# Will this change to a Trainium2 kernel pass its check?

The kernel runs 3 model parts in a row (granite350, mixerl, yuan) on the 8 cores of one Trainium2 chip. It is written with Tile and Bass and kept as a source tree under src/, which a build step joins into one file. The check builds it, runs it in the instruction-level simulator with the race detector on, and compares the outputs with a reference. The source before the change passes.

## The change

~~~diff
--- a/src/order.py
+++ b/src/order.py
@@ -30,7 +30,7 @@
     ("add", 5), ("gate", 6), ("gscale", 6), ("gscale", 7), ("hid", 6), ("gate", 7), ("yscale",), ("hid", 7), ("ygate", 0), ("yrow",), ("ygate", 1),
     ("yact", 0), ("yact", 1), ("yhid", 0), ("ygate", 2), ("yact", 2), ("yhid", 1), ("ygate", 3), ("yact", 3), ("yhid", 2), ("ygate", 4), ("yact", 4),
     ("yhid", 3), ("ygate", 5), ("yact", 5), ("yhid", 4), ("hturn", 6), ("yhid", 5), ("down", 6), ("hturn", 7), ("dsend", 6), ("down", 7),
-    ("dsend", 7), ("ydn", 0, 0), ("ydn", 0, 1), ("ydn", 1, 0), ("ydn", 1, 1), ("add", 6), ("add", 7), ("home", 2), ("yadd", 0, 0), ("show", 0),
-    ("show", 1), ("yadd", 0, 1), ("yadd", 1, 0), ("yadd", 1, 1), ("show", 2), ("show", 3), ("show", 4),
+    ("dsend", 7), ("ydn", 0, 0), ("ydn", 0, 1), ("ydn", 1, 0), ("ydn", 1, 1), ("add", 6), ("add", 7), ("home", 2), ("yadd", 0, 0), ("yhome", 0, 0), ("show", 0),
+    ("show", 1), ("yadd", 0, 1), ("yhome", 0, 1), ("yadd", 1, 0), ("yhome", 1, 0), ("yadd", 1, 1), ("yhome", 1, 1), ("show", 2), ("show", 3), ("show", 4),
 ]
 
--- a/src/outputs.py
+++ b/src/outputs.py
@@ -1,5 +1,4 @@
 from src.common import home
-from src.common.exchange import PIECE
 from src.granite350.plan import OUT
 def kept(k):
     return k.t.g_yall0, k.t.g_yall1, k.t.g_yall2
@@ -12,14 +11,18 @@
         sends += [(left["y1", i], slots(m.m_yall[:, i]), m.m_y[:, i], k.y1_in) for i in range(3)]
     home.send(k, sends)
     return at
+def send_last(k, i, h, at, left):
+    home.send(k, [(left["y2", i, h], (k.t.y_yall0, k.t.y_yall1)[i][:, h], k.t.y_y[:, i, h], k.y2_in[i])])
+    return at
+SENDS = 15
 def show(k, g, at, left):
     inc = k.nc.gpsimd.sem_inc
     if g > 2:
-        k.nc.gpsimd.wait_ge(k.y2_in[g - 3], 2 * PIECE)
+        home.landed(k, [(k.y2_in[g - 3], 2)], SENDS if g == 4 else 0)
         inc(k.shown[f"y_yall{g - 3}"], 1)
         return at
     a, b = OUT[g]
-    home.landed(k, [(k.y0_in[g], b - a), *([(k.y1_in, 3)] if g == 1 else [])], 11 if g == 2 else 0)
+    home.landed(k, [(k.y0_in[g], b - a), *([(k.y1_in, 3)] if g == 1 else [])], 0)
     inc(k.shown[f"g_yall{g}"], 1)
     if g == 1:
         inc(k.shown["m_yall"], 1)
--- a/src/schedule.py
+++ b/src/schedule.py
@@ -4,7 +4,7 @@
 from src.mixerl import channels, finish as mixer_finish, norm, plan as mixer_plan, prepare as mixer_prepare, tokens
 from src.yuan import down, fold, gate, plan as yuan_plan
 STEPS = {
-    "consts": consts.emit, "clear": consts.clear, "home": outputs.send, "show": outputs.show,
+    "consts": consts.emit, "clear": consts.clear, "home": outputs.send, "yhome": outputs.send_last, "show": outputs.show,
     "prepare": prepare.fold, "others": prepare.others, "squares": scales.squares, "scales": scales.scales,
     "turn": front.turn, "project": front.project, "rotate": front.rotate, "split": front.split,
     "peak": attend.peak, "row": attend.row, "score": attend.score, "value": attend.value, "norm": attend.norm, "mix": attend.mix,
--- a/src/yuan/down.py
+++ b/src/yuan/down.py
@@ -1,4 +1,4 @@
-from src.common import banks, exchange, parts, stream
+from src.common import banks, parts, stream
 from src.common.isa import A, P
 from src.yuan.config import BLOCKS
 def down(k, i, h, at, left):
@@ -25,8 +25,7 @@
     (pe, act, dve, pool), bank = parts.collect(k, "y", q, at, left)
     nc.vector.wait_ge(k.pe, pe)
     nc.vector.tensor_tensor(out=m.y_y[:, i, h], in0=k.banks[bank][:, 0:P], in1=m.m_y[:, i], op=A.add).then_inc(k.dve, 1)
-    banks.give(left, bank, (k.dve, dve + 1))
-    nc.gpsimd.wait_ge(k.dve, dve + 1)
-    exchange.gather(k, (m.y_yall0, m.y_yall1)[i][:, h], m.y_y[:, i, h], k.y2_in[i])
+    left["y2", i, h] = (k.dve, dve + 1)
+    banks.give(left, bank, left["y2", i, h])
     return pe, act, dve + 1, pool
 
~~~

## Review

The diff moves the last sends from exchange.gather in src/yuan/down.py to home.send in src/outputs.py and replaces a plain wait with home.landed. From those calls in the diff: how do send and landed in src/common/home.py raise, wait on and count semaphores?

~~~text
$ cat -n src/common/home.py | sed -n '1,60p'
1	from concourse.replica_groups import get_cc_xor_peer_info
2	from src.common.isa import CORES
3	ARMS = 128
4	ENGINES = (16, 16, 16, 16, 8, 8, 8, 8)
5	TOTAL = sum(ENGINES)
6	def send(k, sends):
7	    g = k.nc.gpsimd
8	    for arm in g.switch_core_id(n=ARMS):
9	        rank = arm.logical % CORES
10	        home = get_cc_xor_peer_info(arm.logical, rank)
11	        assert home.peer_dma_mask.bit_count() == ENGINES[rank]
12	        for ready, slots, block, landed in sends:
13	            g.wait_ge(*ready)
14	            g.remote_dma(slots[:, rank], block, landed, k.posted, home.peer_pid, home.peer_routing_id, home.peer_dma_mask)
15	def landed(k, waits, posts):
16	    g = k.nc.gpsimd
17	    for arm in g.switch_core_id(n=ARMS):
18	        rank = arm.logical % CORES
19	        for sem, count in waits if rank == 0 else ():
20	            g.wait_ge(sem, count * TOTAL)
21	        if posts:
22	            g.wait_ge(k.posted, posts * ENGINES[rank])
~~~

Lines 6-22 answer it: each send waits on ready, then posts a remote_dma to slots[:, rank]; landed waits count * TOTAL on rank 0, and posts * ENGINES[rank] on k.posted on every arm. From the hunk in src/outputs.py: what do the ready, slot and count arguments of the other sends look like?

~~~text
$ cat -n src/outputs.py | sed -n '1,60p'
1	from src.common import home
2	from src.common.exchange import PIECE
3	from src.granite350.plan import OUT
4	def kept(k):
5	    return k.t.g_yall0, k.t.g_yall1, k.t.g_yall2
6	def send(k, g, at, left):
7	    m = k.t
8	    a, b = OUT[g]
9	    slots = lambda x: x.rearrange("p (r d) -> p r d", r=8)
10	    sends = [(left["y0", t], slots(kept(k)[g][:, t - a]), m.g_y[:, t], k.y0_in[g]) for t in range(a, b)]
11	    if g == 1:
12	        sends += [(left["y1", i], slots(m.m_yall[:, i]), m.m_y[:, i], k.y1_in) for i in range(3)]
13	    home.send(k, sends)
14	    return at
15	def show(k, g, at, left):
16	    inc = k.nc.gpsimd.sem_inc
17	    if g > 2:
18	        k.nc.gpsimd.wait_ge(k.y2_in[g - 3], 2 * PIECE)
19	        inc(k.shown[f"y_yall{g - 3}"], 1)
20	        return at
21	    a, b = OUT[g]
22	    home.landed(k, [(k.y0_in[g], b - a), *([(k.y1_in, 3)] if g == 1 else [])], 11 if g == 2 else 0)
23	    inc(k.shown[f"g_yall{g}"], 1)
24	    if g == 1:
25	        inc(k.shown["m_yall"], 1)
26	    return at
27	def store(k, outs):
28	    tiles = lambda out: out.rearrange("(t p) d -> p t d", p=128)
29	    for out, (a, b), x in ((outs[0], OUT[0], kept(k)[0]), (outs[0], OUT[1], kept(k)[1]), (outs[1], (0, 3), k.t.m_yall), (outs[0], OUT[2], kept(k)[2])):
30	        k.nc.sync.dma_start(out=tiles(out)[:, a:b], in_=x[:])
31	    for i, (queue, x) in enumerate(((k.nc.scalar, k.t.y_yall0), (k.nc.sync, k.t.y_yall1))):
32	        queue.dma_start(out=outs[2][i * 128 : i * 128 + 128], in_=x[:].rearrange("p h r d -> p (h r d)"))
~~~

Lines 10-12 show sends of four entries each (ready, slots, block, landed), whose slots src/common/home.py:14 indexes by rank, and lines 30-32 store g_yall, m_yall and y_yall with no test of rank there. Named in the diff: y_yall, g_yall, y_y and m_yall. Where is each placed, cleared, shown and read over src?

~~~text
$ grep -rnE 'y_yall|g_yall|m_yall|y_y\b|y2_in|\bshown\b|def clear' src
src/main.py:13:        done = {(sem, 1): [tensors.pop(name)] for name, sem in k.shown.items()}
src/outputs.py:5:    return k.t.g_yall0, k.t.g_yall1, k.t.g_yall2
src/outputs.py:12:        sends += [(left["y1", i], slots(m.m_yall[:, i]), m.m_y[:, i], k.y1_in) for i in range(3)]
src/outputs.py:18:        k.nc.gpsimd.wait_ge(k.y2_in[g - 3], 2 * PIECE)
src/outputs.py:19:        inc(k.shown[f"y_yall{g - 3}"], 1)
src/outputs.py:23:    inc(k.shown[f"g_yall{g}"], 1)
src/outputs.py:25:        inc(k.shown["m_yall"], 1)
src/outputs.py:29:    for out, (a, b), x in ((outs[0], OUT[0], kept(k)[0]), (outs[0], OUT[1], kept(k)[1]), (outs[1], (0, 3), k.t.m_yall), (outs[0], OUT[2], kept(k)[2])):
src/outputs.py:31:    for i, (queue, x) in enumerate(((k.nc.scalar, k.t.y_yall0), (k.nc.sync, k.t.y_yall1))):
src/common/kit.py:14:    k.y0_in, k.y2_in = ([nc.alloc_semaphore(f"{n}{i}") for i in range(c)] for n, c in (("y0_in", 3), ("y2_in", 2)))
src/common/kit.py:17:    k.shown = {n: tc.alloc_semaphore(f"shown {n}", fresh=True) for n in ("g_yall0", "g_yall1", "g_yall2", "m_yall", "y_yall0", "y_yall1")}
src/common/arena.py:11:    "m_bs": ((3, 6), F32), "m_bg": ((3, 8, 6), F32), "g_yall0": ((3, 1024), BF), "g_yall1": ((2, 1024), BF), "g_yall2": ((3, 1024), BF), "m_yall": ((3, 1024), BF),
src/common/arena.py:38:YUAN_OUT = {"y_yall0": ((2, 8, 128), BF), "y_yall1": ((2, 8, 128), BF), "y_y": ((2, 2, 128), BF)}
src/common/consts.py:26:def clear(k, i, at, left):
src/common/consts.py:27:    k.nc.vector.memset((k.t.g_yall0, k.t.g_yall1, k.t.g_yall2, k.t.m_yall)[i][:], 0.0).then_inc(k.dve, 1)
src/yuan/down.py:27:    nc.vector.tensor_tensor(out=m.y_y[:, i, h], in0=k.banks[bank][:, 0:P], in1=m.m_y[:, i], op=A.add).then_inc(k.dve, 1)
src/yuan/down.py:30:    exchange.gather(k, (m.y_yall0, m.y_yall1)[i][:, h], m.y_y[:, i, h], k.y2_in[i])
~~~

The complete list over src shows that clear at src/common/consts.py:27 fills g_yall0 to 2 and m_yall; no printed line clears y_yall0 or y_yall1, declared at src/common/arena.py:38. How does the arena place YUAN_OUT, and who lies in the same bytes before it?

~~~text
$ cat -n src/common/arena.py | sed -n '1,80p'
1	from types import SimpleNamespace
2	from src.common.isa import BANK, BF, F32, P
3	CONSTS = {
4	    "ident": ((128,), BF), "mask": ((128,), BF), "mask_t": ((2, 128), BF), "ones": ((128,), F32), "neg": ((128,), F32),
5	    "half": ((8,), F32), "onesb": ((128,), BF), "negb": ((128,), BF), "rows": ((128,), BF), "cols": ((45,), F32), "colb": ((16,), BF),
6	}
7	GRANITE_W = {"g_wo": ((8, 128), BF), "g_wgu": ((8, 512), BF), "g_wd": ((2, 1024), BF)}
8	MIXER_W = {"m_wtu": ((3, 512), BF), "m_wtd": ((4, 384), BF), "m_wup": ((8, 512), BF), "m_wdn": ((4, 1024), BF), "m_row": ((3, 128), BF), "m_vec": ((3, 128), BF)}
9	YUAN_W = {"y_w": ((8, 1376), BF), "y_wd": ((6, 2048), BF), "y_stage": ((3, 1376), BF), "y_fold": ((2, 344), F32), "y_dg": ((2, 128), BF)}
10	KEPT = {
11	    "m_bs": ((3, 6), F32), "m_bg": ((3, 8, 6), F32), "g_yall0": ((3, 1024), BF), "g_yall1": ((2, 1024), BF), "g_yall2": ((3, 1024), BF), "m_yall": ((3, 1024), BF),
12	    "g_y": ((8, 128), BF), "m_y": ((3, 128), BF), "g_part": ((3, 1024), BF), "g_parts": ((3, 8, 128), BF),
13	}
14	GRANITE_FRONT = {
15	    "g_x": ((8, 1024), BF), "g_wqkv": ((8, 256), BF), "g_gain": ((8,), BF), "g_ga": ((8,), F32), "g_cs": ((8, 2, 32), BF), "g_rstd": ((8,), F32), "g_xt": ((3, 8, 128), BF), "g_ss": ((8,), F32), "g_csr": ((3, 2, 32), F32), "g_t1": ((3, 2, 32), F32), "g_t2": ((3, 2, 32), F32),
16	    "g_qk": ((3, 192), BF), "g_q": ((8, 2, 128), BF), "g_k": ((1024,), BF), "g_v": ((8, 66), BF), "g_nmx": ((2, 2), F32),
17	    "g_nm": ((2,), BF), "g_p": ((8, 2, 128), BF), "g_rs": ((2,), F32), "g_mixn": ((128,), BF),
18	}
19	GRANITE_FFN = {
20	    "g_xs": ((8, 128), BF), "g_mix": ((8, 128), BF), "g_mixg": ((3, 8, 128), BF), "g_x1n": ((8, 128), F32), "g_x1b": ((2, 128), BF),
21	    "g_junk1": ((8, 128), BF), "g_x1": ((8, 65), F32), "g_x1g": ((3, 8, 65), F32), "g_hr": ((8,), F32), "g_cc": ((8,), F32),
22	    "g_th": ((256,), F32), "g_tmp": ((256,), F32), "g_hid": ((2, 256), BF), "g_hidt": ((2, 128), BF),
23	}
24	JUNK = {"y_w": YUAN_W["y_w"], "g_junk": ((1024,), BF)}
25	MIXER = {
26	    "m_h2g": ((8, 210), F32), "m_h": ((3, 128), F32), "m_hb": ((3, 128), BF), "m_u": ((4, 128), BF), "m_mv": ((3, 2), F32), "m_rs": ((3,), F32), "m_sh": ((3,), F32),
27	    "m_x2": ((3, 128), F32), "m_xb": ((3, 128), BF), "m_h2t": ((210,), F32), "m_hid": ((4, 384), BF), "m_srow": ((512,), BF), "m_bcol": ((4,), F32),
28	    "m_rh": ((2, 3), BF), "m_nm": ((3,), BF), "m_nrow": ((384,), BF), "m_rows": ((384,), F32), "m_junk": ((2, 128), BF), "y_t": ((130,), F32), "y_g": ((8, 130), F32),
29	    "m_parts": ((3, 8, 128), BF),
30	}
31	MIXER_PART = {"m_part": ((3, 1024), BF)}
32	MIXER_PRE = {"m_h2g": MIXER["m_h2g"], "m_pre": ((2, 384), F32)}
33	YUAN = {
34	    "y_hr": ((2,), F32), "y_r": ((2,), F32), "y_rh": ((2, 2), BF), "y_rows": ((256,), F32), "y_gh": ((3, 256), F32), "y_th": ((3, 256), F32),
35	    "y_hid": ((6, 256), BF),
36	}
37	YUAN_PARTS = {"y_part": ((4, 1024), BF), "y_parts": ((4, 8, 128), BF)}
38	YUAN_OUT = {"y_yall0": ((2, 8, 128), BF), "y_yall1": ((2, 8, 128), BF), "y_y": ((2, 2, 128), BF)}
39	LAYOUT = [
40	    ("consts", CONSTS, None), ("granite_w", GRANITE_W, None), ("mixer_w", MIXER_W, None), ("yuan_w", YUAN_W, None), ("kept", KEPT, None),
41	    ("junk", JUNK, "yuan_w"), ("front", GRANITE_FRONT, None), ("ffn", GRANITE_FFN, None), ("mixer", MIXER, "front"), ("mixer_part", MIXER_PART, "front"), ("mixer_pre", MIXER_PRE, "front"), ("yuan", {**MIXER, **YUAN}, "front"), ("yuan_out", YUAN_OUT, "front"),
42	    ("yuan_parts", YUAN_PARTS, "mixer_w"),
43	]
44	SIZE = {BF: 2, F32: 4}
45	def bytes_of(shape, dtype):
46	    n = SIZE[dtype]
47	    for d in shape:
48	        n *= d
49	    return (n + 31) // 32 * 32
50	def offsets():
51	    base, end, out = {}, 0, {}
52	    for region, tensors, on in LAYOUT:
53	        at = base[region] = end if on is None else base[on]
54	        for name, (shape, dtype) in tensors.items():
55	            out[name] = at
56	            at += bytes_of(shape, dtype)
57	        end = max(end, at)
58	    return out, end
59	def slab_of(nc):
60	    return nc.sbuf_tensor("slab", [P, offsets()[1] // 4], F32)
61	def open_slab(nc):
62	    table, size = offsets()
63	    start = nc.sbuf_base - size
64	    assert start % 32 == 0
65	    return SimpleNamespace(
66	        **{name: nc.alloc_sbuf_tensor_at(name, [P, *shape], dtype, offset=start + table[name])
67	           for name, (shape, dtype) in {name: x for _, tensors, _ in LAYOUT for name, x in tensors.items()}.items()})
68	def open_banks(nc):
69	    return [nc.alloc_psum_tensor(f"bank{i}", [P, BANK], F32) for i in range(8)]
~~~

src/outputs.py:31-32 stores y_yall on both queues, and src/main.py:13 ties each shown semaphore to a tensor. How does src/main.py run the steps and wait before the stores?

~~~text
$ cat -n src/main.py | sed -n '1,60p'
1	from src import outputs, schedule
2	from src.common import arena, exchange, kit
3	from src.granite350 import plan as granite_plan
4	from src.mixerl import plan as mixer_plan
5	from src.yuan import plan as yuan_plan
6	def input_shard_spec():
7	    return {**granite_plan.SPEC, **mixer_plan.SPEC, **yuan_plan.SPEC}
8	def tile_stack_granite350_mixerl_yuan_kernel(tc, ins, outs):
9	    nc = tc.nc
10	    with arena.slab_of(nc):
11	        k = kit.open_kit(tc, ins)
12	        tensors = {name: x[:] for name, x in vars(k.t).items()}
13	        done = {(sem, 1): [tensors.pop(name)] for name, sem in k.shown.items()}
14	        done[k.end, 5] = [*tensors.values(), *(b[:] for b in k.banks)]
15	        with tc.tile_critical(name="layers", done=done):
16	            schedule.run(k)
17	            nc.gpsimd.wait_ge(k.sent, k.sends * exchange.PIECE)
18	            nc.gpsimd.wait_ge(k.told, k.credits * exchange.CREDIT)
19	            for engine in (nc.tensor, nc.scalar, nc.vector, nc.gpsimd, nc.sync):
20	                engine.drain().then_inc(k.end, 1)
21	        outputs.store(k, outs)
~~~

Lines 38 and 41 of src/common/arena.py put y_yall at the base of front, shared with m_h2g, m_h and m_part. Hazards: an unfilled y_yall read by store off rank 0; reuse of bytes; posts count on k.posted; queue order. What did exchange.gather guard, count and wait on, in src/common/exchange.py?

~~~text
$ cat -n src/common/exchange.py | sed -n '1,70p'
1	PIECE, CREDIT = 16, 16
2	def gather(k, out, mine, landed, pattern="R p f -> S p R f", **sizes):
3	    sent = k.nc.gpsimd.remote_dma_broadcast_einops(out, mine, remote_sem=landed, local_sem=k.sent, repeat=pattern, sizes=sizes or None)
4	    assert sent.ins.remote_sem_inc() == PIECE
5	    k.sends += 1
6	def scatter(k, out, mine, landed):
7	    sent = k.nc.gpsimd.remote_dma_broadcast_einops(out, mine, remote_sem=landed, local_sem=k.sent, rearrange="R p (S f) -> S p R f")
8	    assert sent.ins.remote_sem_inc() == PIECE
9	    k.sends += 1
10	def credit(k, sem):
11	    given = k.nc.gpsimd.remote_sem_update_broadcast(remote_sem=sem, local_sem=k.told)
12	    assert given.ins.remote_sem_inc() == CREDIT
13	    k.credits += 1
~~~

exchange.gather broadcasts with repeat pattern R to S, likely filling y_yall on every core; its lines 2-5 hold no wait of their own, so readiness stood in down.py. Off rank 0 nothing printed now writes y_yall. From alloc_sbuf_tensor_at in arena.py line 66: what do the docs say of reading unwritten or overlaid SBUF?

~~~text
$ grep -rnE '[Uu]ninit|[Uu]nwritten|never written|stale|another tensor|[Pp]oison|[Ll]ast writ' docs
(library or docs, not printed)
~~~

Those docs lines did not decide it. Since the bytes under y_yall had earlier tenants, do the library sources track initialized bytes or a live tensor of each SBUF byte?

~~~text
$ grep -rnE '[Uu]ninit|unwritten|overlaid|potentially conflicting|never been written|not been written|last wrote|last writer|owner of|memory_owner|bad_read|NonInit' lib/concourse
(library or docs, not printed)
~~~

The grep pointed to lib/concourse/bass_interp_rust.pyi:453-465, a switch for uninitialized reads that is on by default and names another tensor's bytes as well. From that result: what exactly does the switch cover, and are there exceptions for DMA reads of SBUF?

~~~text
$ cat -n lib/concourse/bass_interp_rust.pyi | sed -n '436,490p'
(library or docs, not printed)
~~~

Line 27 of src/common/consts.py clears four named tensors. From that and the missing fill of y_yall: which memsets and fills does src hold, which steps call clear, and where are k.posted, m_h2g and m_part named?

~~~text
$ grep -rnE 'memset|iota|"clear"|posted|m_h2g|m_part\b|getattr|vars\(' src
src/main.py:12:        tensors = {name: x[:] for name, x in vars(k.t).items()}
src/schedule.py:7:    "consts": consts.emit, "clear": consts.clear, "home": outputs.send, "show": outputs.show,
src/common/parts.py:7:    part, parts = getattr(k.t, f"{ring}_part"), getattr(k.t, f"{ring}_parts")
src/common/kit.py:7:    k.sent, k.told, k.posted = (nc.alloc_semaphore(n) for n in ("sent", "told", "posted"))
src/common/arena.py:26:    "m_h2g": ((8, 210), F32), "m_h": ((3, 128), F32), "m_hb": ((3, 128), BF), "m_u": ((4, 128), BF), "m_mv": ((3, 2), F32), "m_rs": ((3,), F32), "m_sh": ((3,), F32),
src/common/arena.py:31:MIXER_PART = {"m_part": ((3, 1024), BF)}
src/common/arena.py:32:MIXER_PRE = {"m_h2g": MIXER["m_h2g"], "m_pre": ((2, 384), F32)}
src/common/home.py:14:            g.remote_dma(slots[:, rank], block, landed, k.posted, home.peer_pid, home.peer_routing_id, home.peer_dma_mask)
src/common/home.py:22:            g.wait_ge(k.posted, posts * ENGINES[rank])
src/common/consts.py:6:    nc.vector.memset(t.half[:], -0.5).then_inc(k.dve, 1)
src/common/consts.py:7:    nc.vector.memset(t.ones[:], 1.0).then_inc(k.dve, 1)
src/common/consts.py:8:    nc.vector.memset(t.neg[:], FAR).then_inc(k.dve, 1)
src/common/consts.py:19:    nc.vector.memset(t.g_k[64:128, :], 0.0).then_inc(k.dve, 1)
src/common/consts.py:20:    nc.vector.memset(t.g_q[64:128], 0.0).then_inc(k.dve, 1)
src/common/consts.py:22:    nc.vector.memset(t.g_k[64:65, :], 1.0).then_inc(k.dve, 1)
src/common/consts.py:23:    nc.vector.memset(t.g_v[:, :, 64:65], 1.0).then_inc(k.dve, 1)
src/common/consts.py:27:    k.nc.vector.memset((k.t.g_yall0, k.t.g_yall1, k.t.g_yall2, k.t.m_yall)[i][:], 0.0).then_inc(k.dve, 1)
src/order.py:2:    ("consts",), ("turn", 0, 0), ("squares", 0), ("scales", 0), ("clear", 0), ("clear", 1), ("clear", 2), ("prepare",), ("turn", 1, 1), ("clear", 3),
src/build.py:6:module's names by string (globals(), getattr on a module), assignments to another module's names.
src/build.py:52:            if ours and (n not in self.tree.body or getattr(n, "level", 0)):
src/build.py:85:        at = f"{path_of(self.name)}:{getattr(n, 'lineno', 0)}"
src/build.py:116:            outer = [*a.defaults, *filter(None, a.kw_defaults), *getattr(n, "decorator_list", ())]
src/build.py:117:            outer += [x for x in (*(y.annotation for y in args), getattr(n, "returns", None)) if x]
src/mixerl/tokens.py:62:    exchange.gather(k, m.m_h2g[:], m.m_h2t[:], k.h2_in)
src/mixerl/channels.py:28:        nc.tensor.matmul(b, lhsT=m.m_wup[:, r, j * P : j * P + P], rhs=m.m_h2g[:, r, 0:192].bitcast(BF), start=r == 0, stop=False)
src/mixerl/channels.py:35:        nc.vector.bn_aggr(out=m.m_mv[:, i], in_=m.m_h2g[:, :, 192 + 6 * i : 198 + 6 * i]).then_inc(k.dve, 1)
~~~

The comment at lib/concourse/bass_interp_rust.pyi:461-463 says that by default a read of unwritten bytes, or of bytes last written through another tensor, raises, and that the switch is off where a run does not test its data values; it names no DMA exception. The src grep shows memsets with no y_yall, and clear at src/order.py:2. From STEPS in the diff: how does src/schedule.py run each step and use left?

~~~text
$ cat -n src/schedule.py | sed -n '1,60p'
1	from src import order, outputs
2	from src.common import consts, stream
3	from src.granite350 import attend, ffn, finish as granite_finish, front, output, plan as granite_plan, prepare, scales
4	from src.mixerl import channels, finish as mixer_finish, norm, plan as mixer_plan, prepare as mixer_prepare, tokens
5	from src.yuan import down, fold, gate, plan as yuan_plan
6	STEPS = {
7	    "consts": consts.emit, "clear": consts.clear, "home": outputs.send, "show": outputs.show,
8	    "prepare": prepare.fold, "others": prepare.others, "squares": scales.squares, "scales": scales.scales,
9	    "turn": front.turn, "project": front.project, "rotate": front.rotate, "split": front.split,
10	    "peak": attend.peak, "row": attend.row, "score": attend.score, "value": attend.value, "norm": attend.norm, "mix": attend.mix,
11	    "send": output.send_mix, "resid": output.residual, "rturn": output.turn,
12	    "gscale": ffn.scales, "gate": ffn.gate, "hid": ffn.hidden, "hturn": ffn.turn, "down": ffn.down, "dsend": ffn.send_parts, "add": granite_finish.add,
13	    "mvec": mixer_prepare.spread, "mstat": norm.stats, "mcenter": norm.center, "mscale": norm.scale, "mup": tokens.up, "mdn": tokens.down,
14	    "mout": tokens.hand_out, "mprep": channels.prepare, "mdev": channels.deviations, "mrow": channels.rows, "mcup": channels.up, "mcor": channels.correct,
15	    "mbias": channels.add_bias, "mcdn": channels.down,
16	    "madd": mixer_finish.add, "mhand": mixer_finish.hand_over,
17	    "diag": fold.diagonals, "fold": fold.fold, "yscale": gate.scales, "yrow": gate.rows, "ygate": gate.gate, "yact": gate.activate, "yhid": gate.hidden,
18	    "ydn": down.down, "yadd": down.add,
19	}
20	def load(k):
21	    gates = lambda *blocks: yuan_plan.gates(k, blocks)
22	    tokens, up, down = mixer_plan.loads(k)
23	    stream.start(k, granite_plan.loads(k))
24	    stream.start(k, mixer_plan.first(k))
25	    bursts = [[*granite_plan.later(k), *tokens], [*up, *gates(0)], [*down, *gates(1, 2)], gates(3, 4, 5, 6, 7), yuan_plan.downs(k)]
26	    exchanges = k.x1_in[2], k.stat_in[2], k.h2_in, k.yt_in
27	    stream.trickle(k, [*bursts[0], *(x for landed, burst in zip(exchanges, bursts[1:]) for x in (stream.until(landed), *burst))])
28	def run(k):
29	    load(k)
30	    left = {"free": tuple((b, (k.pe, 0)) for b in range(8))}
31	    left["junk"], left["rotation"] = (k.act, 0), (k.dve, 0)
32	    at = (0, 0, 0, 0)
33	    for what, *args in order.ORDER:
34	        at = STEPS[what](k, *args, at, left)
~~~

Whether the posts count of 15 fits depends on the send groups, so from OUT in src/outputs.py: what are the group bounds, which order lines call home and show, and where are the left keys y0 and y1 set?

~~~text
$ grep -rnE 'OUT = |OUT: |"home"|"show"|left\["y[012]"|check_uninit' src
src/outputs.py:10:    sends = [(left["y0", t], slots(kept(k)[g][:, t - a]), m.g_y[:, t], k.y0_in[g]) for t in range(a, b)]
src/outputs.py:12:        sends += [(left["y1", i], slots(m.m_yall[:, i]), m.m_y[:, i], k.y1_in) for i in range(3)]
src/schedule.py:7:    "consts": consts.emit, "clear": consts.clear, "home": outputs.send, "show": outputs.show,
src/common/arena.py:38:YUAN_OUT = {"y_yall0": ((2, 8, 128), BF), "y_yall1": ((2, 8, 128), BF), "y_y": ((2, 2, 128), BF)}
src/common/arena.py:39:LAYOUT = [
src/order.py:18:    ("mstat", 2), ("fold", 0, 0, 0), ("mix", 5), ("mprep", 3), ("send", 5), ("home", 0), ("peak", 6, 2), ("peak", 6, 3), ("fold", 0, 1, 1),
src/order.py:29:    ("madd", 1), ("fold", 6, 0, 0), ("mhand", 1), ("madd", 2), ("fold", 6, 1, 0), ("diag", 7), ("home", 1), ("fold", 7, 0, 1), ("fold", 7, 1, 1),
src/order.py:33:    ("dsend", 7), ("ydn", 0, 0), ("ydn", 0, 1), ("ydn", 1, 0), ("ydn", 1, 1), ("add", 6), ("add", 7), ("home", 2), ("yadd", 0, 0), ("show", 0),
src/order.py:34:    ("show", 1), ("yadd", 0, 1), ("yadd", 1, 0), ("yadd", 1, 1), ("show", 2), ("show", 3), ("show", 4),
src/granite350/plan.py:9:OUT = [(0, 3), (3, 5), (5, 8)]
src/granite350/finish.py:9:    left["y0", t] = (k.dve, dve + 1)
src/granite350/finish.py:10:    banks.give(left, bank, left["y0", t])
src/mixerl/norm.py:7:    nc.vector.wait_ge(*left["y0", i])
src/mixerl/finish.py:9:    left["y1", i] = (k.dve, dve + 1)
src/mixerl/finish.py:10:    banks.give(left, bank, left["y1", i])
src/mixerl/finish.py:17:    nc.tensor.wait_ge(*left["y1", i])
src/mixerl/finish.py:19:    nc.scalar.wait_ge(*left["y1", i])
~~~

OUT spans 3 + 2 + 3 = 8 sends, y1 adds 3, y2 adds 4, so SENDS = 15 fits k.posted, and each y2 wait follows its yadd. The lines show no fill for y_yall off rank 0. Open: the race detector's view of older front tenants. Does the check stop on the store's read of y_yall?

## Verdict

1. The change replaces exchange.gather of y_y with home.send, followed by home.landed. 2. Before, gather ran with pattern "R p f -> S p R f" (exchange.py:2-3), likely filling y_yall on every core, and show waited for 2 * PIECE on every core. Now home.py:9-14 likely delivers to rank 0 of each group, and home.py:19-20 waits on arrivals on rank 0 alone. 3. Counts: rank 0 waits 2 * TOTAL for two h sends from eight ranks; posts are 8 + 3 + 4 = 15. Both fit. 4. Order: the new order places each yhome right after its yadd, and the DVE count stored in left["y2", i, h] is the one home.py:13 waits for. No cycle appears. 5. Reuse of bytes: y_yall0, y_yall1 and y_y lie at the base of front (arena.py:38, 41), over g_x, m_h2g, m_h and m_part. Their last accesses were not all read, so a race there stays open, weighed as unlikely because the send still follows yadd. 6. Deciding risk: outputs.py:31-32 stores both y_yall tiles with no rank test. consts.py:27 clears g_yall0-2 and m_yall, not y_yall, and the grep over src for memset shows no fill of y_yall. Off rank 0 those bytes are unwritten or another tensor's, such as m_part. bass_interp_rust.pyi:461-465 raises on that by default. The store likely fails as a bad read.

Forecast: bad read.

## The check

~~~text
tile_stack_granite350_mixerl_yuan.py: 38 modules, 1290 lines
E   concourse.bass_interp.WorkerFailure: Worker process crashed during simulation: 2 (exit code 1), 4 (exit code 1), 5 (exit code 1), 6 (exit code 1), 7 (exit code 1), 8 (exit code 1)
E   Worker 2 raised RuntimeError: Attempt to read data for sbuf tensor timed_kernel/y_yall0_194 (id: 107) accessed memory that's potentially conflicting with
E     - timed_kernel/m_part_185 (debug: Some(OpDebugInfo(OpDebugInfoData { op_name: None, tensorizer_id: None, filename: Some("tile_stack_granite350_mixerl_yuan.py"), lineno: Some(1245), bass_funcname: Some("common_arena__open_slab"), kernel_name: Some("test_tile_stack_granite350_mixerl_yuan:timed_kernel"), 
E    [len(self.mem_ids) = 111]
E   caused by RuntimeError: in instruction I-9382: OpDebugInfo(OpDebugInfoData { op_name: None, tensorizer_id: None, filename: Some("tile_stack_granite350_mixerl_yuan.py"), lineno: Some(129), bass_funcname: Some("outputs__store"), kernel_name: Some("test_tile_stack_granite350_mixerl_yuan:timed_kernel"), 
E   (The other workers' errors are in this exception's `raised`, and on stderr.)
1 failed
~~~

## Finding the cause

Worker 2 stopped at outputs.store because it read y_yall0 where m_part was last written. A fill must follow m_part's last use and precede any remote write. From the clear step at src/common/consts.py:27: what does it wait for, and what counts does it return?

~~~text
$ cat -n src/common/consts.py | sed -n '1,40p'
1	from src.common.isa import A
2	FAR = -(2.0**100)
3	def emit(k, at, left):
4	    nc, t = k.nc, k.t
5	    pe, act, dve, pool = at
6	    nc.vector.memset(t.half[:], -0.5).then_inc(k.dve, 1)
7	    nc.vector.memset(t.ones[:], 1.0).then_inc(k.dve, 1)
8	    nc.vector.memset(t.neg[:], FAR).then_inc(k.dve, 1)
9	    nc.vector.wait_ge(k.dve, dve + 2)
10	    nc.vector.tensor_copy(t.onesb[:], t.ones[:]).then_inc(k.dve, 1)
11	    nc.vector.wait_ge(k.dve, dve + 3)
12	    nc.vector.tensor_copy(t.negb[:], t.neg[:]).then_inc(k.dve, 1)
13	    nc.gpsimd.wait_ge(k.dve, dve + 4)
14	    nc.gpsimd.affine_select(out=t.ident[:], in_=t.onesb[:], pattern=[[-1, 128]], compare_op=A.is_equal, fill=0.0, base=0, channel_multiplier=1).then_inc(k.pool, 1)
15	    nc.gpsimd.wait_ge(k.dve, dve + 5)
16	    nc.gpsimd.affine_select(out=t.mask[:], in_=t.negb[:], pattern=[[1, 128]], compare_op=A.is_gt, fill=0.0, base=0, channel_multiplier=-1).then_inc(k.pool, 1)
17	    for h in range(2):
18	        nc.gpsimd.affine_select(out=t.mask_t[:, h], in_=t.negb[:], pattern=[[-1, 128]], compare_op=A.is_gt, fill=0.0, base=0, channel_multiplier=1).then_inc(k.pool, 1)
19	    nc.vector.memset(t.g_k[64:128, :], 0.0).then_inc(k.dve, 1)
20	    nc.vector.memset(t.g_q[64:128], 0.0).then_inc(k.dve, 1)
21	    nc.vector.wait_ge(k.dve, dve + 6)
22	    nc.vector.memset(t.g_k[64:65, :], 1.0).then_inc(k.dve, 1)
23	    nc.vector.memset(t.g_v[:, :, 64:65], 1.0).then_inc(k.dve, 1)
24	    left["ident"], left["masks"], left["operands"] = (k.pool, pool + 1), (k.pool, pool + 4), (k.dve, dve + 9)
25	    return pe, act, dve + 9, pool + 4
26	def clear(k, i, at, left):
27	    k.nc.vector.memset((k.t.g_yall0, k.t.g_yall1, k.t.g_yall2, k.t.m_yall)[i][:], 0.0).then_inc(k.dve, 1)
28	    k.nc.gpsimd.wait_ge(k.dve, at[2] + 1)
29	    return at[0], at[1], at[2] + 1, at[3]
~~~

From src/common/arena.py:31, 38 and 41, m_part lies under y_yall, so its sends must have been read before a fill. From the yscale and yrow steps named in src/schedule.py:17: which engine waits on the yuan token exchange in gate.py, and when do vector instructions follow it?

~~~text
$ cat -n src/yuan/gate.py | sed -n '1,70p'
1	from src.common import banks, exchange, pe as group, rms
2	from src.common.isa import A, BF, F, P, X
3	from src.yuan.config import BLOCKS, EPS, HIDDEN, TILES, TOKENS
4	def scales(k, at, left):
5	    nc, m = k.nc, k.t
6	    sums = m.y_g[:, :, P : P + TILES].rearrange("p r i -> p i r")
7	    pe, act, dve, pool = rms.scale(k, at, sums, m.y_hr[:], 4 * EPS, (k.yt_in, exchange.PIECE))
8	    nc.vector.wait_ge(k.pool, pool)
9	    nc.vector.tensor_copy(m.y_rh[:, 0], m.y_hr[:]).then_inc(k.dve, 1)
10	    nc.vector.wait_ge(k.dve, dve + 1)
11	    nc.vector.tensor_tensor(out=m.y_rh[:, 1], in0=m.y_hr[:], in1=m.y_rh[:, 0], op=A.subtract).then_inc(k.dve, 1)
12	    nc.vector.tensor_scalar(out=m.y_r[:], in0=m.y_hr[:], scalar1=2.0, scalar2=None, op0=A.mult).then_inc(k.dve, 1)
13	    left["y halves"], left["y scales"] = (k.dve, dve + 2), (k.dve, dve + 3)
14	    return pe, act, dve + 3, pool
15	def rows(k, at, left):
16	    nc, m = k.nc, k.t
17	    pe, act, dve, pool = at
18	    bank = banks.take(k, left)
19	    b = k.banks[bank]
20	    nc.tensor.wait_ge(*left["y halves"])
21	    group.spread(nc, b, [[m.y_rh[:, q, i : i + 1] for q in range(2)] for i in range(TILES)], m.ident).then_inc(k.pe, 1)
22	    nc.scalar.wait_ge(k.pe, pe + 1)
23	    nc.scalar.copy(m.y_rows[:], b[:, 0:TOKENS]).then_inc(k.act, 1)
24	    left["y rows"] = (k.act, act + 1)
25	    banks.give(left, bank, left["y rows"])
26	    return pe + 1, act + 1, dve, pool
27	def gate(k, j, at, left):
28	    nc, m = k.nc, k.t
29	    pe, act, dve, pool = at
30	    a, n = BLOCKS[j]
31	    nc.tensor.wait_ge(k.fold, 32)
32	    nc.tensor.wait_ge(k.yt_in, exchange.PIECE)
33	    pair = left["y gate banks", j] = [None, None]
34	    for half, c in enumerate((a, HIDDEN + a)):
35	        b = pair[half] = banks.take(k, left)
36	        group.product(nc, k.banks[b][0:n, 0:TOKENS], [(m.y_w[:, r, c : c + n], m.y_g[:, r, 0:P].bitcast(BF)) for r in range(8)]).then_inc(k.pe, 1)
37	    left["gates", j] = pe
38	    return pe + 2, act, dve, pool
39	def activate(k, j, at, left):
40	    nc, m = k.nc, k.t
41	    pe, act, dve, pool = at
42	    n, b = BLOCKS[j][1], left["y gate banks", j][0]
43	    z, th = m.y_gh[0:n, j % 3], m.y_th[0:n, j % 3]
44	    nc.vector.wait_ge(*left["y rows"])
45	    nc.vector.wait_ge(k.pe, left["gates", j] + 1)
46	    nc.vector.tensor_tensor(out=z, in0=k.banks[b][0:n, 0:TOKENS], in1=m.y_rows[0:n], op=A.mult).then_inc(k.dve, 1)
47	    nc.scalar.wait_ge(k.dve, dve + 1)
48	    nc.scalar.activation(out=th, in_=z, func=F.Tanh).then_inc(k.act, 1)
49	    left["y tanh", j] = (k.act, act + 1)
50	    banks.give(left, b, (k.dve, dve + 1))
51	    return pe, act + 1, dve + 1, pool
52	def hidden(k, j, at, left):
53	    nc, m = k.nc, k.t
54	    pe, act, dve, pool = at
55	    n, b = BLOCKS[j][1], left["y gate banks", j][1]
56	    z, th = m.y_gh[0:n, j % 3], m.y_th[0:n, j % 3]
57	    nc.vector.wait_ge(*left["y tanh", j])
58	    nc.vector.scalar_tensor_tensor(out=th, in0=th, scalar=1.0, in1=z, op0=A.add, op1=A.mult).then_inc(k.dve, 1)
59	    nc.vector.wait_ge(k.pe, left["gates", j] + 2)
60	    nc.vector.wait_ge(k.dve, dve + 1)
61	    nc.vector.tensor_tensor(out=m.y_hid[0:n, j], in0=k.banks[b][0:n, 0:TOKENS], in1=th, op=A.mult).then_inc(k.dve, 1)
62	    left["y hidden", j] = (k.dve, dve + 2)
63	    banks.give(left, b, left["y hidden", j])
64	    return pe, act, dve + 2, pool
~~~

From left["y1"] at src/mixerl/finish.py:9-19 and the y_t tile in arena.py:28: does the yuan token exchange leave each core after that core has collected the mixer parts, so that its arrival shows m_part was delivered?

~~~text
$ cat -n src/mixerl/finish.py | sed -n '1,50p'
1	from src.common import banks, exchange, parts, pe as group
2	from src.common.isa import A, BF, F, P
3	def add(k, i, at, left):
4	    nc, m = k.nc, k.t
5	    (pe, act, dve, pool), bank = parts.collect(k, "m", i, at, left)
6	    nc.vector.wait_ge(*left["x2 + b"])
7	    nc.vector.wait_ge(k.pe, pe)
8	    nc.vector.tensor_tensor(out=m.m_y[:, i], in0=k.banks[bank][:, 0:P], in1=m.m_x2[:, i], op=A.add).then_inc(k.dve, 1)
9	    left["y1", i] = (k.dve, dve + 1)
10	    banks.give(left, bank, left["y1", i])
11	    return pe, act, dve + 1, pool
12	def hand_over(k, i, at, left):
13	    nc, m = k.nc, k.t
14	    pe, act, dve, pool = at
15	    bank = banks.take(k, left)
16	    b = k.banks[bank][:].bitcast(BF)[:, 0:P]
17	    nc.tensor.wait_ge(*left["y1", i])
18	    group.turn(nc, b, [m.m_y[:, i]], m.ident).then_inc(k.pe, 1)
19	    nc.scalar.wait_ge(*left["y1", i])
20	    nc.scalar.activation(out=m.m_junk[:, i], in_=m.m_y[:, i], func=F.Square, scale=2.0**-4, accum_out=m.y_t[:, P + i : P + i + 1]).then_inc(k.act, 1)
21	    nc.vector.wait_ge(k.pe, pe + 1)
22	    nc.vector.tensor_copy(m.y_t[:, i * 64 : i * 64 + 64].bitcast(BF), b).then_inc(k.dve, 1)
23	    banks.give(left, bank, (k.dve, dve + 1))
24	    if i == 1:
25	        nc.gpsimd.wait_ge(k.act, act + 1)
26	        nc.gpsimd.wait_ge(k.dve, dve + 1)
27	        exchange.gather(k, m.y_g[:], m.y_t[:], k.yt_in)
28	    return pe + 1, act + 1, dve + 1, pool
~~~

The name of m_part is built in src/common/parts.py:7, per the earlier grep for getattr. Which engines write a part tile, what does the scatter wait for, and what does collect wait on for the parts of every core?

~~~text
$ cat -n src/common/parts.py | sed -n '1,60p'
1	from src.common import banks, exchange, pe as group
2	from src.common.isa import A, F, P
3	RINGS = {"g": (3, 8), "m": (3, 3), "y": (4, 4)}
4	def place(k, ring, q):
5	    slots = RINGS[ring][0]
6	    s = q % slots
7	    part, parts = getattr(k.t, f"{ring}_part"), getattr(k.t, f"{ring}_parts")
8	    return part[:, s], parts[:, s], k.parts_in[ring][s], q // slots
9	def spread(k, ring, q, at, pair, left, ready, scale=None):
10	    nc = k.nc
11	    pe, act, dve, pool = at
12	    part, parts, landed, again = place(k, ring, q)
13	    if again:
14	        ok = k.parts_ok[q % RINGS[ring][0]]
15	        nc.vector.wait_ge(ok, exchange.CREDIT * again)
16	        nc.scalar.wait_ge(ok, exchange.CREDIT * again)
17	    a, b = (k.banks[x][:] for x in pair)
18	    nc.vector.wait_ge(k.pe, ready - 1)
19	    nc.scalar.wait_ge(k.pe, ready)
20	    if scale is None:
21	        nc.vector.tensor_copy(part[:, 0:512], a).then_inc(k.dve, 1)
22	        nc.scalar.copy(part[:, 512:1024], b).then_inc(k.act, 1)
23	    else:
24	        nc.vector.tensor_scalar(out=part[:, 0:512], in0=a, scalar1=scale, scalar2=None, op0=A.mult).then_inc(k.dve, 1)
25	        nc.scalar.activation(out=part[:, 512:1024], in_=b, func=F.Copy, scale=scale).then_inc(k.act, 1)
26	    banks.give(left, pair[0], (k.dve, dve + 1))
27	    banks.give(left, pair[1], (k.act, act + 1))
28	    nc.gpsimd.wait_ge(k.dve, dve + 1)
29	    nc.gpsimd.wait_ge(k.act, act + 1)
30	    exchange.scatter(k, parts, part, landed)
31	    return pe, act + 1, dve + 1, pool
32	def collect(k, ring, q, at, left):
33	    nc = k.nc
34	    _, parts, landed, again = place(k, ring, q)
35	    bank = banks.take(k, left)
36	    nc.tensor.wait_ge(landed, exchange.PIECE * (again + 1))
37	    group.total(nc, k.banks[bank][:, 0:P], parts, k.t.ident).then_inc(k.pe, 1)
38	    left["parts read", ring, q] = (k.pe, at[0] + 1)
39	    return (at[0] + 1, at[1], at[2], at[3]), bank
40	def release(k, ring, q, left):
41	    slots, pieces = RINGS[ring]
42	    if q + slots < pieces:
43	        k.nc.gpsimd.wait_ge(*left["parts read", ring, q])
44	        exchange.credit(k, k.parts_ok[q % slots])
~~~

The place of a fill in the order decides its safety on both sides. From the diff's hunk in src/order.py: where do the mixer steps end, and where do yscale, yrow, yhid and ydn stand?

~~~text
$ cat -n src/order.py | sed -n '1,36p'
1	ORDER = [
2	    ("consts",), ("turn", 0, 0), ("squares", 0), ("scales", 0), ("clear", 0), ("clear", 1), ("clear", 2), ("prepare",), ("turn", 1, 1), ("clear", 3),
3	    ("project", 0), ("squares", 1), ("turn", 2, 0), ("scales", 1), ("squares", 2), ("project", 1), ("rotate", 0), ("scales", 2), ("project", 2),
4	    ("rotate", 1), ("split", 0), ("rotate", 2), ("split", 1), ("peak", 0, 0), ("others",), ("split", 2), ("diag", 0), ("row", 0), ("peak", 1, 0),
5	    ("turn", 3, 1), ("row", 1), ("peak", 2, 0), ("peak", 2, 1), ("score", 0, 0), ("row", 2), ("value", 0, 0), ("score", 1, 0), ("norm", 0),
6	    ("mix", 0), ("value", 1, 0), ("squares", 3), ("send", 0), ("score", 2, 0), ("norm", 1), ("score", 2, 1), ("mix", 1), ("scales", 3), ("mvec",),
7	    ("value", 2, 0), ("value", 2, 1), ("send", 1), ("norm", 2), ("mix", 2), ("send", 2), ("project", 3), ("rotate", 3), ("turn", 4, 0),
8	    ("squares", 4), ("split", 3), ("scales", 4), ("turn", 5, 1), ("resid", 0), ("project", 4), ("squares", 5), ("rturn", 0), ("resid", 1),
9	    ("rotate", 4), ("scales", 5), ("resid", 2), ("rturn", 1), ("turn", 6, 0), ("project", 5), ("rturn", 2), ("peak", 3, 0), ("rotate", 5),
10	    ("split", 4), ("squares", 6), ("peak", 3, 1), ("split", 5), ("scales", 6), ("turn", 7, 1), ("project", 6), ("squares", 7), ("rotate", 6),
11	    ("split", 6), ("scales", 7), ("row", 3), ("gscale", 0), ("peak", 4, 0), ("gate", 0), ("hid", 0), ("project", 7), ("gscale", 1), ("hturn", 0),
12	    ("gate", 1), ("gscale", 2), ("rotate", 7), ("down", 0), ("hid", 1), ("hturn", 1), ("gate", 2), ("dsend", 0), ("down", 1), ("hid", 2),
13	    ("hturn", 2), ("down", 2), ("dsend", 1), ("split", 7), ("score", 3, 0), ("dsend", 2), ("peak", 4, 1), ("peak", 4, 2), ("peak", 4, 3),
14	    ("score", 3, 1), ("value", 3, 0), ("row", 4), ("peak", 5, 0), ("peak", 5, 1), ("value", 3, 1), ("score", 4, 0), ("score", 4, 1), ("score", 4, 2),
15	    ("norm", 3), ("peak", 5, 2), ("value", 4, 0), ("mix", 3), ("peak", 5, 3), ("value", 4, 1), ("value", 4, 2), ("send", 3), ("norm", 4), ("row", 5),
16	    ("peak", 6, 0), ("mix", 4), ("add", 0), ("score", 5, 0), ("score", 5, 1), ("send", 4), ("mstat", 0), ("score", 5, 2), ("peak", 6, 1),
17	    ("value", 5, 0), ("mprep", 0), ("value", 5, 1), ("add", 1), ("value", 5, 2), ("mstat", 1), ("norm", 5), ("mprep", 1), ("mprep", 2), ("add", 2),
18	    ("mstat", 2), ("fold", 0, 0, 0), ("mix", 5), ("mprep", 3), ("send", 5), ("home", 0), ("peak", 6, 2), ("peak", 6, 3), ("fold", 0, 1, 1),
19	    ("diag", 1), ("row", 6), ("peak", 7, 0), ("peak", 7, 1), ("score", 6, 0), ("score", 6, 1), ("score", 6, 2), ("mcenter", 0), ("peak", 7, 2),
20	    ("value", 6, 0), ("score", 6, 3), ("value", 6, 1), ("mscale", 0), ("resid", 3), ("value", 6, 2), ("mup", 0), ("value", 6, 3), ("norm", 6),
21	    ("peak", 7, 3), ("rturn", 3), ("mcenter", 1), ("mix", 6), ("resid", 4), ("row", 7), ("mscale", 1), ("rturn", 4), ("mup", 1), ("score", 7, 0),
22	    ("mcenter", 2), ("score", 7, 1), ("score", 7, 2), ("value", 7, 0), ("mscale", 2), ("score", 7, 3), ("mup", 2), ("value", 7, 1), ("value", 7, 2),
23	    ("value", 7, 3), ("norm", 7), ("mdn",), ("mix", 7), ("resid", 5), ("fold", 1, 0, 1), ("mout",), ("rturn", 5), ("mbias",), ("fold", 1, 1, 1),
24	    ("fold", 2, 0, 0), ("send", 6), ("gate", 3), ("gscale", 3), ("fold", 2, 1, 0), ("fold", 3, 0, 0), ("send", 7), ("fold", 3, 1, 0), ("diag", 4),
25	    ("hid", 3), ("gate", 4), ("gscale", 4), ("hid", 4), ("hturn", 3), ("down", 3), ("hturn", 4), ("dsend", 3), ("down", 4), ("mcup", 0), ("mdev",),
26	    ("mcup", 1), ("dsend", 4), ("gscale", 5), ("mrow",), ("mcup", 2), ("mcor", 0), ("mcor", 1), ("mcup", 3), ("mcor", 2), ("mcor", 3), ("gate", 5),
27	    ("hid", 5), ("mcdn", 0), ("mcdn", 1), ("mcdn", 2), ("add", 3), ("add", 4), ("fold", 4, 0, 0), ("hturn", 5), ("resid", 6), ("down", 5),
28	    ("dsend", 5), ("fold", 4, 1, 1), ("rturn", 6), ("resid", 7), ("fold", 5, 0, 0), ("rturn", 7), ("madd", 0), ("fold", 5, 1, 0), ("mhand", 0),
29	    ("madd", 1), ("fold", 6, 0, 0), ("mhand", 1), ("madd", 2), ("fold", 6, 1, 0), ("diag", 7), ("home", 1), ("fold", 7, 0, 1), ("fold", 7, 1, 1),
30	    ("add", 5), ("gate", 6), ("gscale", 6), ("gscale", 7), ("hid", 6), ("gate", 7), ("yscale",), ("hid", 7), ("ygate", 0), ("yrow",), ("ygate", 1),
31	    ("yact", 0), ("yact", 1), ("yhid", 0), ("ygate", 2), ("yact", 2), ("yhid", 1), ("ygate", 3), ("yact", 3), ("yhid", 2), ("ygate", 4), ("yact", 4),
32	    ("yhid", 3), ("ygate", 5), ("yact", 5), ("yhid", 4), ("hturn", 6), ("yhid", 5), ("down", 6), ("hturn", 7), ("dsend", 6), ("down", 7),
33	    ("dsend", 7), ("ydn", 0, 0), ("ydn", 0, 1), ("ydn", 1, 0), ("ydn", 1, 1), ("add", 6), ("add", 7), ("home", 2), ("yadd", 0, 0), ("yhome", 0, 0), ("show", 0),
34	    ("show", 1), ("yadd", 0, 1), ("yhome", 0, 1), ("yadd", 1, 0), ("yhome", 1, 0), ("yadd", 1, 1), ("yhome", 1, 1), ("show", 2), ("show", 3), ("show", 4),
35	]
~~~

The order lines show mhand 1 sends y_t before madd 2, so yt_in proves m_part slots 0 and 1 delivered, not slot 2 under y_yall1. Bytes past y_parts in the mixer_w region may suit y_yall1 instead. From src/common/arena.py:8 and 42: who reads m_wdn, and which engine waits in rms.scale?

~~~text
$ grep -rnE 'm_wdn|m_wup\b|def scale|wait_ge\(\*?(landed|ready|after|come|sums)|"m", [a-z]|yuan_parts' src
src/common/parts.py:36:    nc.tensor.wait_ge(landed, exchange.PIECE * (again + 1))
src/common/arena.py:8:MIXER_W = {"m_wtu": ((3, 512), BF), "m_wtd": ((4, 384), BF), "m_wup": ((8, 512), BF), "m_wdn": ((4, 1024), BF), "m_row": ((3, 128), BF), "m_vec": ((3, 128), BF)}
src/common/arena.py:42:    ("yuan_parts", YUAN_PARTS, "mixer_w"),
src/common/home.py:13:            g.wait_ge(*ready)
src/common/banks.py:4:    k.nc.tensor.wait_ge(*ready)
src/common/stream.py:9:        queue.wait_ge(*ready)
src/common/rms.py:9:def scale(k, at, sums, out, eps, landed):
src/common/rms.py:12:    nc.vector.wait_ge(*landed)
src/granite350/ffn.py:4:def scales(k, t, at, left):
src/granite350/scales.py:12:def scales(k, t, at, left):
src/mixerl/norm.py:26:def scale(k, i, at, left):
src/mixerl/plan.py:11:    up = [("w_up", None, m.m_wup[:, c : c + 2], rows("w_c0up")[:, c : c + 2]) for c in (0, 2, 4, 6)]
src/mixerl/plan.py:12:    return out, up, [("w_dn", None, m.m_wdn[:, c], rows("w_c0down")[:, c]) for c in range(4)]
src/mixerl/channels.py:12:    group.product(nc, row, [(m.colb[:, r : r + 1], m.m_wup[:, r, cols]) for r in range(8)]).then_inc(k.pe, 1)
src/mixerl/channels.py:13:    group.product(nc, col, [(m.m_wup[:, r, cols], m.colb[:, 8 + r : 9 + r]) for r in range(8)]).then_inc(k.pe, 1)
src/mixerl/channels.py:28:        nc.tensor.matmul(b, lhsT=m.m_wup[:, r, j * P : j * P + P], rhs=m.m_h2g[:, r, 0:192].bitcast(BF), start=r == 0, stop=False)
src/mixerl/channels.py:99:            mm = nc.tensor.matmul(k.banks[b][:], lhsT=m.m_hid[:, j, i * P : i * P + P], rhs=m.m_wdn[:, j, half * 512 : half * 512 + 512], start=j == 0, stop=j == 3)
src/mixerl/channels.py:101:    return parts.spread(k, "m", i, (pe + 2, act, dve, pool), pair, left, pe + 2)
src/mixerl/finish.py:5:    (pe, act, dve, pool), bank = parts.collect(k, "m", i, at, left)
src/yuan/gate.py:4:def scales(k, at, left):
~~~

The grep showed that src/common/rms.py:12 makes the vector engine wait on yt_in, and that m_wdn is read at channels.py:99 by the tensor engine. So y_yall0 can be zeroed after yscale and y_yall1, placed under m_wdn, after madd 2. Does the kernel pass with both fills placed ahead of the yuan parts' sends?

Worker 2 stops in outputs.store: it reads y_yall0 where m_part was last written. arena.py:31, 38 and 41 put both tiles at the base of front. The change replaced exchange.gather in down.py by home.send, which fills y_yall on rank 0 alone, while outputs.py:31-32 still stores it on every core; clear at consts.py:27 zeroes only g_yall and m_yall. The cure zeroes y_yall before ydn sends parts, so no remote y2 write can come first. In the old layout m_part slot 2, bytes 4096 to 6144, lies under y_yall1, and yt_in shows only slots 0 and 1 delivered, since mhand 1 precedes madd 2. y_yall1 therefore moves behind y_parts, at 8192 + 8192 = 16384 of mixer_w, inside m_wdn (14336 to 22528), which the tensor engine reads before madd.

~~~diff
--- a/src/common/arena.py
+++ b/src/common/arena.py
@@ -34,8 +34,8 @@
     "y_hr": ((2,), F32), "y_r": ((2,), F32), "y_rh": ((2, 2), BF), "y_rows": ((256,), F32), "y_gh": ((3, 256), F32), "y_th": ((3, 256), F32),
     "y_hid": ((6, 256), BF),
 }
-YUAN_PARTS = {"y_part": ((4, 1024), BF), "y_parts": ((4, 8, 128), BF)}
-YUAN_OUT = {"y_yall0": ((2, 8, 128), BF), "y_yall1": ((2, 8, 128), BF), "y_y": ((2, 2, 128), BF)}
+YUAN_PARTS = {"y_part": ((4, 1024), BF), "y_parts": ((4, 8, 128), BF), "y_yall1": ((2, 8, 128), BF)}
+YUAN_OUT = {"y_yall0": ((2, 8, 128), BF), "y_y": ((2, 2, 128), BF)}
 LAYOUT = [
     ("consts", CONSTS, None), ("granite_w", GRANITE_W, None), ("mixer_w", MIXER_W, None), ("yuan_w", YUAN_W, None), ("kept", KEPT, None),
     ("junk", JUNK, "yuan_w"), ("front", GRANITE_FRONT, None), ("ffn", GRANITE_FFN, None), ("mixer", MIXER, "front"), ("mixer_part", MIXER_PART, "front"), ("mixer_pre", MIXER_PRE, "front"), ("yuan", {**MIXER, **YUAN}, "front"), ("yuan_out", YUAN_OUT, "front"),
--- a/src/common/consts.py
+++ b/src/common/consts.py
@@ -24,7 +24,7 @@
     left["ident"], left["masks"], left["operands"] = (k.pool, pool + 1), (k.pool, pool + 4), (k.dve, dve + 9)
     return pe, act, dve + 9, pool + 4
 def clear(k, i, at, left):
-    k.nc.vector.memset((k.t.g_yall0, k.t.g_yall1, k.t.g_yall2, k.t.m_yall)[i][:], 0.0).then_inc(k.dve, 1)
+    k.nc.vector.memset((k.t.g_yall0, k.t.g_yall1, k.t.g_yall2, k.t.m_yall, k.t.y_yall0, k.t.y_yall1)[i][:], 0.0).then_inc(k.dve, 1)
     k.nc.gpsimd.wait_ge(k.dve, at[2] + 1)
     return at[0], at[1], at[2] + 1, at[3]
 
--- a/src/order.py
+++ b/src/order.py
@@ -26,11 +26,11 @@
     ("mcup", 1), ("dsend", 4), ("gscale", 5), ("mrow",), ("mcup", 2), ("mcor", 0), ("mcor", 1), ("mcup", 3), ("mcor", 2), ("mcor", 3), ("gate", 5),
     ("hid", 5), ("mcdn", 0), ("mcdn", 1), ("mcdn", 2), ("add", 3), ("add", 4), ("fold", 4, 0, 0), ("hturn", 5), ("resid", 6), ("down", 5),
     ("dsend", 5), ("fold", 4, 1, 1), ("rturn", 6), ("resid", 7), ("fold", 5, 0, 0), ("rturn", 7), ("madd", 0), ("fold", 5, 1, 0), ("mhand", 0),
-    ("madd", 1), ("fold", 6, 0, 0), ("mhand", 1), ("madd", 2), ("fold", 6, 1, 0), ("diag", 7), ("home", 1), ("fold", 7, 0, 1), ("fold", 7, 1, 1),
+    ("madd", 1), ("fold", 6, 0, 0), ("mhand", 1), ("madd", 2), ("clear", 5), ("fold", 6, 1, 0), ("diag", 7), ("home", 1), ("fold", 7, 0, 1), ("fold", 7, 1, 1),
     ("add", 5), ("gate", 6), ("gscale", 6), ("gscale", 7), ("hid", 6), ("gate", 7), ("yscale",), ("hid", 7), ("ygate", 0), ("yrow",), ("ygate", 1),
     ("yact", 0), ("yact", 1), ("yhid", 0), ("ygate", 2), ("yact", 2), ("yhid", 1), ("ygate", 3), ("yact", 3), ("yhid", 2), ("ygate", 4), ("yact", 4),
     ("yhid", 3), ("ygate", 5), ("yact", 5), ("yhid", 4), ("hturn", 6), ("yhid", 5), ("down", 6), ("hturn", 7), ("dsend", 6), ("down", 7),
-    ("dsend", 7), ("ydn", 0, 0), ("ydn", 0, 1), ("ydn", 1, 0), ("ydn", 1, 1), ("add", 6), ("add", 7), ("home", 2), ("yadd", 0, 0), ("yhome", 0, 0), ("show", 0),
+    ("dsend", 7), ("clear", 4), ("ydn", 0, 0), ("ydn", 0, 1), ("ydn", 1, 0), ("ydn", 1, 1), ("add", 6), ("add", 7), ("home", 2), ("yadd", 0, 0), ("yhome", 0, 0), ("show", 0),
     ("show", 1), ("yadd", 0, 1), ("yhome", 0, 1), ("yadd", 1, 0), ("yhome", 1, 0), ("yadd", 1, 1), ("yhome", 1, 1), ("show", 2), ("show", 3), ("show", 4),
 ]
 
~~~

The check likely passes: off rank 0 the store reads zeros written through y_yall0 and y_yall1, and on rank 0 the remote rows arrive after the fills. The remaining doubt is whether the race detector accepts the fill of y_yall0 over m_part and y_y over its slot 2.

~~~text
tile_stack_granite350_mixerl_yuan.py: 38 modules, 1290 lines
Relative error of output 0 in the simulator: 1.579e-03
Relative error of output 1 in the simulator: 3.446e-03
Relative error of output 2 in the simulator: 4.530e-03
1 passed
~~~

The fix was run again with one part left out at a time (lines of the changed kernel):
- src/common/arena.py:37: needed; without it: E   concourse.bass_interp.WorkerRaceCondition: Worker process crashed during simulation: 1 (exit code 1), 2 (exit code 1), 3 (exit code 1), 4 (exit code 1), 8 (exit code 1)
- src/common/consts.py:27: needed; without it: E   IndexError: tuple index out of range
- src/order.py:29: needed; without it: E   concourse.bass_interp.WorkerFailure: Worker process crashed during simulation: 2 (exit code 1), 3 (exit code 1), 4 (exit code 1), 5 (exit code 1), 6 (exit code 1), 7 (exit code 1)
- src/order.py:33: needed; without it: E   concourse.bass_interp.WorkerFailure: Worker process crashed during simulation: 2 (exit code 1), 3 (exit code 1), 4 (exit code 1), 5 (exit code 1), 6 (exit code 1), 7 (exit code 1), 8 (exit code 1)

## Why

In src/outputs.py the change sends y_y through home.send, whose peer (src/common/home.py:10) is rank 0, instead of exchange.gather. Yet store still reads y_yall0 and y_yall1 with no rank test, and clear filled neither, so off rank 0 nothing wrote through them. Worker 2 stopped in outputs.store, reading y_yall0 in bytes potentially conflicting with m_part. With both cleared before the ydn steps and y_yall1 moved into m_wdn's bytes, the run passed; with one order line left out, either one, a WorkerFailure came back, its tensor not printed. Without the part at src/common/arena.py:37 came a WorkerRaceCondition, its accesses not printed.

In these runs, storing y_yall on every core held with exchange.gather, or with home.send, both clears and the new place of y_yall1, and failed with home.send when a clear or that place was missing.

Read before the verdict: src/common/home.py:1-60, src/outputs.py:1-60, src/common/arena.py:1-80, src/main.py:1-60, src/common/exchange.py:1-70, lib/concourse/bass_interp_rust.pyi:436-490, src/schedule.py:1-60.
